# Will this change to a Trainium2 kernel pass its check?

The kernel runs 3 model parts in a row (t5enc, olmod, granited) on the 8 cores of one Trainium2 chip. It is written with Tile and Bass and kept as a source tree under src/, which a build step joins into one file. The check builds it, runs it in the instruction-level simulator with the race detector on, and compares the outputs with a reference. The source before the change passes.

## The change

~~~diff
--- a/src/olmod/consts.py
+++ b/src/olmod/consts.py
@@ -18,7 +18,7 @@
 def build_rotation(k):
     nc = k.nc
     nc.vector.tensor_scalar(k.row_b[:, 1, 64:128], k.row_b[:, 1, 64:128], -1.0, None, ALU.mult)
-    ps = k.ps("b", [P, 6], F32)
+    ps = k.ps("early", [P, 6], F32)
     rows_to_columns(nc, ps, [k.row_b[:, i, :] for i in range(6)], k.const["ones"][0:1, 0:1])
     cols = k.sb("cols", [P, 6], F32)
     nc.vector.tensor_copy(cols[:], ps[:])
--- a/src/olmod/inputs.py
+++ b/src/olmod/inputs.py
@@ -1,7 +1,7 @@
 from src.common.stream import KIB, Load, LoadList, by_partition, row
 from src.common.types import BF16, D, P
 from src.olmod.config import B, DC, FL, HD, HL, NG, NJ, NL
-PIECE = 4 * KIB
+PIECE = 8 * KIB
 def load_list(k):
     k.kc, k.vc, k.wg, k.wu = [], [], [None] * DC, [None] * DC
     k.wd, k.wd_tiles = [[None] * 4 for _ in range(2)], [[], []]
@@ -48,14 +48,9 @@
     for f in range(n):
         cols = t[:, f, :].rearrange("p (n q k) -> p n q k", n=2, q=2)
         k.wd[half][f0 + f] = [[cols[:, n, q, :] for q in range(2)] for n in range(2)]
-    return Load(t, _down_rows(k)[half][:, f0 : f0 + n, :], piece=4 * KIB)
+    return Load(t, _down_rows(k)[half][:, f0 : f0 + n, :])
 def _down(k):
     return [_down_blocks(k, "down", half, f0, 2) for half, f0 in ((0, 0), (0, 2), (1, 0))]
 def _last_down(k):
-    loads = [_down_blocks(k, "down_f", 1, 2, 1)]
-    last = [k.sb("down_q", [P, 2, 512], BF16, slot=q) for q in range(2)]
-    cut = _down_rows(k)[1][:, 3, :].rearrange("p (n q k) -> p n q k", n=2, q=2)
-    k.wd_tiles[1] += last
-    k.wd[1][3] = [[last[q][:, n, :] for q in range(2)] for n in range(2)]
-    return loads + [Load(last[q], cut[:, :, q, :]) for q in range(2)]
+    return [_down_blocks(k, "down_f", 1, f, 1) for f in (2, 3)]
 
--- a/src/olmod/plan.py
+++ b/src/olmod/plan.py
@@ -4,36 +4,36 @@
 PAGE = 4096
 def _pages(span):
     return [span.at + PAGE * g for g in range(span.size // PAGE)]
-_KEYS = _pages(A) + _pages(K)
+_KEYS = _pages(A) + [s.at + PAGE * i for s in (I, N, M) for i in range(2)]
 _VALUES = _pages(L) + _pages(D) + _pages(A)
+_E = K.at + 16384
 assert len(_KEYS) == len(_VALUES) == NG
 PLACES = {
     "wqkv": places(8192, I.at, N.at, M.at),
     "k": places(PAGE, *_KEYS),
     "v": places(PAGE, *_VALUES),
-    "kt": places(PAGE, *(s.at + PAGE * i for s in (I, N, M) for i in range(2))),
-    "wo": place(I.at, 8192),
+    "kt": place(K.at, PAGE, 6),
+    "wo": place(M.at, 8192),
     "z_mine": place(I.at + PAGE, PAGE),
-    "gate": places(8192, K.at, K.at + 16384, L.at, D.at),
-    "up": places(8192, K.at + 8192, M.at, L.at + 8192, A.at),
+    "gate": places(8192, I.at, K.at, L.at, D.at),
+    "up": places(8192, N.at, K.at + 8192, L.at + 8192, A.at),
     "down": places(8192, A.at + 8192, A.at + 16384, F.at),
-    "down_f": place(I.at, PAGE),
-    "down_q": place(B.at + 2 * PAGE, 2048, 2),
+    "down_f": places(PAGE, M.at, M.at + PAGE),
     "sg": place(B.at + 3 * PAGE, PAGE),
     "x1n": place(D.at, PAGE),
     "res": place(D.at + PAGE, 2048),
     "xn": place(J.at, PAGE),
     "gains": place(S.end - 1024, 1024),
     "d_mine": place(E.at + 3072, 544),
-    "e": place(N.at, 4352),
-    "et": place(N.at + 4352, 3264),
-    "x1t": place(N.at, 1536),
-    "mt_all": place(N.at + 1536, 1536),
-    "junk": place(N.at + 3072, 256, 2),
-    "hidt": place(N.at + 3584, 384, 2),
+    "e": place(_E, 4352),
+    "et": place(_E + 4352, 3264),
+    "x1t": place(_E, 1536),
+    "mt_all": place(_E + 1536, 1536),
+    "junk": place(_E + 3072, 256, 2),
+    "hidt": place(_E + 3584, 384, 2),
 }
 PLACES |= pack(
-    [C.whole], {"ss_all": 384, "a_all": 4096, "b_all": 4160, "z_all": 4096, "d_all": 2080, "a_mine": 512, "b_mine": 544, "ss_m": 32}
+    [C.whole], {"a_all": 4096, "b_all": 4160, "z_all": 4096, "d_all": 2080, "a_mine": 512, "b_mine": 544, "ss_m": 32}
 )
 PLACES |= pack(
     [(J.at + PAGE, J.end), Q.whole, H.whole],
@@ -46,7 +46,7 @@
 PLACES |= pack(
     [(O.at, O.at + 3072), (S.at, S.end - 1024)],
     {
-        "xt": 1536, "sq": 384, "ss_mine": 384, "qkg": 768, "vn": 512, "ss_row": 32, "ss_junk": 384, "scales": 32, "mx": 32, "m": 32,
+        "xt": 1536, "sq": 384, "ss_mine": 384, "ss_all": 384, "qkg": 768, "vn": 512, "ss_row": 32, "ss_junk": 384, "scales": 32, "mx": 32, "m": 32,
         "nb": 32, "sums": 32, "den": 32, "diag_den": 384, "rden": 384, "mixt": 192, "ss_a": 32, "r_a": 32, "diag": 96,
         "ss_parts": 32, "hid": (1024, 2),
     },
@@ -54,5 +54,6 @@
 BANKS = {
     "tp": (7, 5, 6),
     "b": (0, 1, 2, 3, 4),
+    "early": (6, 4, 7, 5),
 }
 
--- a/src/olmod/qkv.py
+++ b/src/olmod/qkv.py
@@ -12,13 +12,13 @@
 def project_qk(k):
     nc = k.nc
     wq, wk = k.wqkv[:2]
-    k.ps_qk = k.ps("b", [P, 2 * HL, B], F32)
+    k.ps_qk = k.ps("early", [P, 2 * HL, B], F32)
     for t, w in enumerate((wq, wk)):
         for h in range(HL):
             accumulate(nc, k.ps_qk[:, HL * t + h, :], [(w[:, c, h * HD : (h + 1) * HD], k.xt[:, c, :]) for c in range(DC)])
     sq = k.sb("sq", [P, 2 * HL, B], BF16)
     nc.scalar.activation(sq[:], k.ps_qk[:], ACT.Square)
-    ps_ss = k.ps("b", [1, 2, B], F32)
+    ps_ss = k.ps("early", [1, 2, B], F32)
     sum_partitions(nc, ps_ss[:], [sq[:, h::HL, :] for h in range(HL)], k.const["ones"][:, 0:1])
     k.ss_mine = k.sb("ss_mine", [1, 2 * B], F32)
     nc.vector.tensor_copy(k.ss_mine[:], ps_ss[:].rearrange("o t b -> o (t b)"))
@@ -26,7 +26,7 @@
     nc = k.nc
     qkg = k.sb("qkg", [P, 2 * HL, B], F32)
     nc.vector.tensor_tensor(qkg[:], k.ps_qk[:], k.gqk.unsqueeze(2).to_broadcast([P, 2 * HL, B]), ALU.mult)
-    ps = k.ps("b", [P, 2 * HL, B], F32)
+    ps = k.ps("early", [P, 2 * HL, B], F32)
     accumulate(nc, ps[:], [(k.rot[:], qkg[:])])
     heads = lambda h: ps[:, h : h + HL, :].rearrange("p h b -> p b h")
     n = B // NR
--- a/src/olmod/stages.py
+++ b/src/olmod/stages.py
@@ -14,8 +14,9 @@
 def alloc_x(k):
     k.xn = k.sb("xn", [B, CORES, NL], BF16)
     k.x = k.xn[:].rearrange("b r n -> b (r n)")
+    k.ss_all = k.sb("ss_all", [CORES, 2 * B], F32)
+    k.v_dram = k.nc.dram_tensor("v_new_rows", [B, NL], BF16)
 def alloc_landing(k):
-    k.ss_all = k.sb("ss_all", [CORES, 2 * B], F32)
     k.a_all = k.sb("a_all", [B, CORES, NL], BF16)
     k.b_all = k.sb("b_all", [B, CORES, ROW], F32)
     k.z_all = k.sb("z_all", [B, CORES, NL], BF16)
@@ -23,8 +24,7 @@
     k.nc.gpsimd.memset(k.d_all[:], 0.0)
     k.ss_m = k.sb("ss_m", [ROWS2, 1], F32)
     k.nc.gpsimd.memset(k.ss_m[:], 1.0)
-    k.landing = [k.ss_all, k.a_all, k.b_all, k.z_all, k.d_all]
-    k.v_dram = k.nc.dram_tensor("v_new_rows", [B, NL], BF16)
+    k.landing = [k.a_all, k.b_all, k.z_all, k.d_all]
 def alloc_sends(k):
     k.a_mine, k.b_mine = k.sb("a_mine", [B, NL], BF16), k.sb("b_mine", [B, ROW], F32)
     k.hid = [k.sb("hid", [B, HC], BF16) for _ in range(2)]
@@ -33,25 +33,25 @@
 def project(k):
     transpose_x(k)
     project_qk(k)
+    project_v(k)
+    k.loads.take(6)
     k.exchange.stack_row(k.ss_all, k.ss_mine)
+def rotate(k):
+    build_rotation(k)
+    rotate_qk(k)
 def attend(k, idle):
-    build_rotation(k)
-    kt = {0: keys_transpose(k, 0)}
-    rotate_qk(k)
+    kt = {}
     for g in range(NG):
-        if g:
-            kt[g] = keys_transpose(k, g)
-        if g < 6 or g == 9:
+        kt[g] = keys_transpose(k, g)
+        if g < 6 or g in (9, 11):
             k.loads.take()
         if g == 2:
             open_scores(k)
-        if g == NT - 1:
-            project_v(k)
         if g % NT == 0 and g:
             scores(k, g // NT - 1, kt)
     row_scales(k)
     scores(k, NR - 1, kt)
-    k.loads.take(2)
+    k.loads.take()
     softmax(k)
     idle("part 2")
     transpose_weights(k)
@@ -70,9 +70,8 @@
     output_projection(k)
     ex.gather_rows(k.b_all, k.b_mine, B)
     residual_on_pe(k)
-    idle("part 4", "part 5")
     k.loads.take()
-    idle("first loads")
+    idle("part 4", "part 5", "first loads")
     first_residual(k)
     idle("constants")
     k.nc.scalar.preload_act_table_set("silu_and_others")
--- a/src/schedule.py
+++ b/src/schedule.py
@@ -29,12 +29,12 @@
     t5enc_output.alloc_outputs(enc)
     olmod.alloc_x(olmo)
     beside = lambda late: olmo.loads.take(1 if late else 8, behind=enc.last_mm)
-    t5enc.feed_forward(enc, olmo.xn, beside, lambda rows: first_rows(enc, olmo, rows))
+    amid = lambda: olmod.project(olmo), lambda: olmod.rotate(olmo)
+    t5enc.feed_forward(enc, [olmo.xn, olmo.ss_all], beside, lambda rows: first_rows(enc, olmo, rows), amid)
     late = idle_work(enc, gran)
     idle = lambda *names: [late.pop(name)() for name in names]
     encoder_to_olmo(enc, olmo)
     granited_inputs.load_small(gran)
-    olmod.project(olmo)
     olmod.attend(olmo, idle)
     olmod.feed_forward(olmo, idle)
     olmo_to_granite(olmo, gran, idle)
@@ -60,7 +60,7 @@
 def encoder_to_olmo(enc, olmo):
     olmod.alloc_landing(olmo)
     t5enc_output.open_outputs(enc, olmo.landing)
-    olmo.loads.take(12)
+    olmo.loads.take(6)
     for n in range(2):
         t5enc_output.send_output(enc, n)
     olmod_consts.build_late_constants(olmo)
--- a/src/t5enc/output.py
+++ b/src/t5enc/output.py
@@ -4,7 +4,7 @@
 from src.common.types import BF16, CORES, D, F32, P
 from src.t5enc.config import DC, FT, OUTPUT_PIECES, T, TH, TT
 COLS = 512
-DOWN_BANKS = ((4, 5, 6, 7), (4, 5, 6, 7), (5, 6, 7, 5), (1, 2, 3, 5), (1, 5, 6, 7), (1, 5, 6, 7))
+DOWN_BANKS = ((4, 5, 6, 7), (4, 5, 7, 4), (5, 6, 7, 5), (2, 3, 4, 1), (2, 5, 6, 7), (2, 5, 6, 7))
 def alloc_outputs(k):
     k.yall = k.nc.dram_tensor("t5enc_rows", [T, CORES - 1, DC], BF16)
     k.zall, k.yown, k.leaving = [], [], {}
@@ -52,8 +52,8 @@
             shares = [(ident[:], k.zall[n][:, r, m::2]) for r in range(CORES)]
             last = accumulate(k.nc, acc[:, m, :], [*shares, (k.x1res[:, m, n * P : (n + 1) * P], ident[:])])
         pipe.signal(last, "added")
-        pipe.wait(k.nc.vector, "added")
-        pipe.signal(k.nc.vector.tensor_copy(own[:].rearrange("t (q m) -> t m q", m=2), acc[:]), "rows")
+        pipe.wait(k.nc.scalar, "added")
+        pipe.signal(k.nc.scalar.copy(own[:].rearrange("t (q m) -> t m q", m=2), acc[:]), "rows")
     k.yown.append(own)
     return own
 def send_output(k, n):
--- a/src/t5enc/plan.py
+++ b/src/t5enc/plan.py
@@ -59,6 +59,6 @@
     "tot": (7,),
     "ffn": (0, 1, 2, 3),
     "down": tuple(range(8)),
-    "rows": (4, 4, 1, 1, 7, 6),
+    "rows": (4, 4, 0, 1, 0, 1),
 }
 
--- a/src/t5enc/stages.py
+++ b/src/t5enc/stages.py
@@ -99,10 +99,10 @@
     ffn_matmuls(k, 0, 1, "u", second[1], (0,))
     rstd_chain(k, 0)
     k.exchange.close()
-def feed_forward(k, landing, beside, first_rows):
+def feed_forward(k, landing, beside, first_rows, amid):
     k.hid = [[None] * FT for _ in range(2)]
     k.x1all[1] = k.sb("x1all", [P, 2, CORES, HALF], BF16, slot=1)
-    k.exchange.open([k.x1all[1], k.ssall[1], *alloc_sums(k, 2), landing], sends=6)
+    k.exchange.open([k.x1all[1], k.ssall[1], *alloc_sums(k, 2), *landing], sends=7)
     first, second = k.first_ffn
     ffn_matmuls(k, 0, 0, "g", first[0], (1,))
     k.loads.take(behind=k.last_mm)
@@ -133,8 +133,10 @@
     gate_up_whole(k, 1, 1)
     first_rows(sum_part(k, 0))
     gate_up_whole(k, 1, 2)
+    amid[0]()
     down_part(k, 1)
     gate_up_whole(k, 1, 3)
+    amid[1]()
     sum_part(k, 1)
     gate_up_whole(k, 1, 4)
     k.exchange.close()
~~~

## Review

The change moves OLMo projection and rotation into the encoder feed-forward and rearranges SBUF places and PSUM banks. This look is to find which places the plan gives in the spans A, K, I, N, M and the others.

~~~text
$ cat -n src/olmod/plan.py | sed -n '1,60p'
1	from src.common.arena import pack, place, places
2	from src.common.spans import A, B, C, D, E, F, H, I, J, K, L, M, N, O, Q, S
3	from src.olmod.config import NG
4	PAGE = 4096
5	def _pages(span):
6	    return [span.at + PAGE * g for g in range(span.size // PAGE)]
7	_KEYS = _pages(A) + _pages(K)
8	_VALUES = _pages(L) + _pages(D) + _pages(A)
9	assert len(_KEYS) == len(_VALUES) == NG
10	PLACES = {
11	    "wqkv": places(8192, I.at, N.at, M.at),
12	    "k": places(PAGE, *_KEYS),
13	    "v": places(PAGE, *_VALUES),
14	    "kt": places(PAGE, *(s.at + PAGE * i for s in (I, N, M) for i in range(2))),
15	    "wo": place(I.at, 8192),
16	    "z_mine": place(I.at + PAGE, PAGE),
17	    "gate": places(8192, K.at, K.at + 16384, L.at, D.at),
18	    "up": places(8192, K.at + 8192, M.at, L.at + 8192, A.at),
19	    "down": places(8192, A.at + 8192, A.at + 16384, F.at),
20	    "down_f": place(I.at, PAGE),
21	    "down_q": place(B.at + 2 * PAGE, 2048, 2),
22	    "sg": place(B.at + 3 * PAGE, PAGE),
23	    "x1n": place(D.at, PAGE),
24	    "res": place(D.at + PAGE, 2048),
25	    "xn": place(J.at, PAGE),
26	    "gains": place(S.end - 1024, 1024),
27	    "d_mine": place(E.at + 3072, 544),
28	    "e": place(N.at, 4352),
29	    "et": place(N.at + 4352, 3264),
30	    "x1t": place(N.at, 1536),
31	    "mt_all": place(N.at + 1536, 1536),
32	    "junk": place(N.at + 3072, 256, 2),
33	    "hidt": place(N.at + 3584, 384, 2),
34	}
35	PLACES |= pack(
36	    [C.whole], {"ss_all": 384, "a_all": 4096, "b_all": 4160, "z_all": 4096, "d_all": 2080, "a_mine": 512, "b_mine": 544, "ss_m": 32}
37	)
38	PLACES |= pack(
39	    [(J.at + PAGE, J.end), Q.whole, H.whole],
40	    {
41	        "zeros": 1024, "ident_f": 512, "ones_f": 512, "row_b": 1536, "row_g": 1024, "kt_new": 3072, "v_new": 3072,
42	        "mask_b": 1280, "qm": 768, "rot": 512, "perm": 192, "cols": 32,
43	    },
44	)
45	PLACES |= pack([(E.at + 3072 + 544, E.end)], {"perm_f": 384, "mask_a": 64, "eps": 32})
46	PLACES |= pack(
47	    [(O.at, O.at + 3072), (S.at, S.end - 1024)],
48	    {
49	        "xt": 1536, "sq": 384, "ss_mine": 384, "qkg": 768, "vn": 512, "ss_row": 32, "ss_junk": 384, "scales": 32, "mx": 32, "m": 32,
50	        "nb": 32, "sums": 32, "den": 32, "diag_den": 384, "rden": 384, "mixt": 192, "ss_a": 32, "r_a": 32, "diag": 96,
51	        "ss_parts": 32, "hid": (1024, 2),
52	    },
53	)
54	BANKS = {
55	    "tp": (7, 5, 6),
56	    "b": (0, 1, 2, 3, 4),
57	}
~~~

The plan shows the old places but offsets are given relative to spans. Hazards: spans J, Q, H, O and S used earlier than before, banks 4 to 7 in early, exchange slots and sends. Which offsets and sizes do the spans have?

~~~text
$ cat -n src/common/spans.py | sed -n '1,60p'
1	from dataclasses import dataclass
2	@dataclass(frozen=True)
3	class Span:
4	    at: int
5	    size: int
6	    @property
7	    def end(self):
8	        return self.at + self.size
9	    @property
10	    def whole(self):
11	        return self.at, self.end
12	_NEXT = [0]
13	def _span(size):
14	    at = _NEXT[0]
15	    _NEXT[0] += size
16	    return Span(at, size)
17	A = _span(24576)
18	B = _span(20480)
19	C = _span(16384)
20	D = _span(8192)
21	E = _span(4096)
22	F = _span(24576)
23	G = _span(12288)
24	H = _span(3072)
25	I = _span(8192)
26	J = _span(6144)
27	K = _span(24576)
28	L = _span(16384)
29	M = _span(12288)
30	N = _span(8192)
31	O = _span(6144)
32	Q = _span(10752)
33	S = _span(5984)
34	SHARED = _span(512)
35	SBUF_BYTES = 212832
36	assert _NEXT[0] == SBUF_BYTES, _NEXT
~~~

Next to the span table, this look is to find which encoder tiles lie in those spans and which banks the encoder uses.

~~~text
$ cat -n src/t5enc/plan.py | sed -n '1,66p'
1	from src.common.arena import pack, place, places
2	from src.common.spans import A, B, C, D, E, F, G, H, I, J, K, M, N, O, Q, S
3	from src.t5enc.config import FT, HALF, T, TT, ZW
4	_QKV = C.at + 4096
5	_MIX = F.at
6	assert J.end == K.at == _MIX + 54272
7	PLACES = {
8	    "xraw": place(A.at, 24576),
9	    "mixall": place(A.at, 12288, 2),
10	    "xgT": place(B.at, 24576),
11	    "wd": place(B.at, 20480),
12	    "wk": place(_QKV, 4096, 2),
13	    "wq": place(_QKV + 8192, 4096, 2),
14	    "wv": place(_QKV + 16384, 8192),
15	    "x1all": places(12288, M.at, C.at),
16	    "gs": place(_QKV + 8192, 4 * HALF, 2),
17	    "us": place(_QKV + 11264, 4 * HALF, 2),
18	    "ge": place(_QKV + 14336, 4 * HALF, 2),
19	    "hid": place(G.at, 2 * HALF, 2 * FT),
20	    "z": places(4096, G.at + 8192, M.at + 8192),
21	    "zall": place(F.at, 4096, TT),
22	    "yown": place(E.at, 512, TT),
23	    "kT": place(_MIX, 3072),
24	    "qT": place(_MIX + 3072, 3072),
25	    "v": place(_MIX + 6144, 3072),
26	    "Z": place(_MIX + 9216, 2 * ZW, 4),
27	    "SB": place(_MIX + 20480, 4 * T, 3),
28	    "P": place(_MIX + 29696, 2 * T, 4),
29	    "PT": place(_MIX + 35840, 4 * TT * HALF, 2),
30	    "warm": place(_MIX + 20480, 1024),
31	    "junk": place(_MIX + 23552, 1536),
32	    "junk2": place(_MIX + 35840, 1536),
33	    "Rh": place(H.at, 3072),
34	    "wg": place(K.at, 20480),
35	    "wu": place(K.at + 20480, 15360),
36	    "wu_late": place(K.at + 35840, 5120),
37	    "wo": place(N.at, 8192),
38	}
39	PLACES |= pack(
40	    [(O.at, S.end)],
41	    {
42	        "xsl": 3072, "x1res": 3072, "mix": 3072, "x1g": 3072, "R": 3072, "sq": (768, 2), "flip": 256, "gT": 64, "gT2": 32,
43	        "gv": 256, "gv2": 512, "ss": 96, "ms": 32, "rstd": 32, "rstdh": 32, "hi": (32, 2), "lo": (32, 2), "mhalf": 32,
44	        "total": 32, "ssown": 1536, "ssall0": 1536, "nmax": (32, 4), "rsum": (32, 4), "probe": 32, "newton": (32, 3),
45	    },
46	)
47	assert PLACES["sq"].slots[-1] + 768 == Q.end and D.end == E.at and G.end == H.at
48	PLACES["ssall"] = places(1536, *PLACES.pop("ssall0").slots, *PLACES["R"].slots)
49	BANKS = {
50	    "warm": (2,),
51	    "gains": (3, 4),
52	    "R": (4, 5),
53	    "kq0": (0, 1, 2, 3),
54	    "xT": (4, 5, 6, 7),
55	    "acc": (7, 6),
56	    "S": (0, 2),
57	    "PT": (4, 5),
58	    "ss": (6, 4),
59	    "tot": (7,),
60	    "ffn": (0, 1, 2, 3),
61	    "down": tuple(range(8)),
62	    "rows": (4, 4, 1, 1, 7, 6),
63	}
~~~

The OLMo plan does not show when its tiles are made. This look is to find the order of the encoder feed-forward and where the new amid callbacks fall in it.

~~~text
$ cat -n src/t5enc/stages.py | sed -n '84,150p'
84	        oproj_part(k, 0, m, 0)
85	        oproj_part(k, 0, m, 1)
86	        finish_x1(k, 0, m)
87	        step(10 + m)
88	    square_sums(k, 0)
89	    mix(k, 0, 1)
90	    k.Rh = k.sb("Rh", [P, T], F32)
91	    u[10].transpose()
92	    u[11].normalize()
93	    first, second = k.first_ffn = ffn_banks(k, 0), ffn_banks(k, 1)
94	    ffn_matmuls(k, 0, 0, "g", first[0], (0,))
95	    ffn_matmuls(k, 0, 1, "g", second[0], (0,))
96	    u[11].transpose()
97	    ffn_matmuls(k, 0, 0, "u", first[1], (0,))
98	    mix(k, 1, 1)
99	    ffn_matmuls(k, 0, 1, "u", second[1], (0,))
100	    rstd_chain(k, 0)
101	    k.exchange.close()
102	def feed_forward(k, landing, beside, first_rows):
103	    k.hid = [[None] * FT for _ in range(2)]
104	    k.x1all[1] = k.sb("x1all", [P, 2, CORES, HALF], BF16, slot=1)
105	    k.exchange.open([k.x1all[1], k.ssall[1], *alloc_sums(k, 2), landing], sends=6)
106	    first, second = k.first_ffn
107	    ffn_matmuls(k, 0, 0, "g", first[0], (1,))
108	    k.loads.take(behind=k.last_mm)
109	    ffn_matmuls(k, 0, 0, "u", first[1], (1,))
110	    gate_up(k, 0, 1, (1,), second)
111	    rstd_spread(k, 0)
112	    ffn_hidden(k, 0, 0, *first)
113	    ffn_hidden(k, 0, 1, *second)
114	    for m in range(2):
115	        for pair in range(2):
116	            oproj_part(k, 1, m, pair)
117	        finish_x1(k, 1, m)
118	    third = gate_up(k, 0, 2, (0,))
119	    square_sums(k, 1)
120	    gate_up(k, 0, 2, (1,), third)
121	    ffn_hidden(k, 0, 2, *third)
122	    beside(False)
123	    gate_up_whole(k, 0, 3)
124	    gate_up_whole(k, 0, 4)
125	    beside(True)
126	    last = ffn_banks(k, 0)
127	    ffn_matmuls(k, 1, 0, "g", last[0])
128	    rstd_chain(k, 1)
129	    ffn_matmuls(k, 1, 0, "u", last[1])
130	    rstd_spread(k, 1)
131	    ffn_hidden(k, 1, 0, *last)
132	    down_part(k, 0)
133	    gate_up_whole(k, 1, 1)
134	    first_rows(sum_part(k, 0))
135	    gate_up_whole(k, 1, 2)
136	    down_part(k, 1)
137	    gate_up_whole(k, 1, 3)
138	    sum_part(k, 1)
139	    gate_up_whole(k, 1, 4)
140	    k.exchange.close()
~~~

The OLMo plan does not show how stages follow each other. This look is to find the order of encoder, OLMo and loads in the schedule.

~~~text
$ cat -n src/schedule.py | sed -n '1,80p'
1	from src.common.consts import build_shared
2	from src.common.handover import columns_to_rows
3	from src.common.program import Layer, Program
4	from src.granited import consts as granited_consts
5	from src.granited import inputs as granited_inputs
6	from src.granited import plan as granited_plan
7	from src.granited import stages as granited
8	from src.granited.config import GATHERED, START
9	from src.olmod import consts as olmod_consts
10	from src.olmod import inputs as olmod_inputs
11	from src.olmod import output as olmod_output
12	from src.olmod import plan as olmod_plan
13	from src.olmod import stages as olmod
14	from src.t5enc import inputs as t5enc_inputs
15	from src.t5enc import output as t5enc_output
16	from src.t5enc import plan as t5enc_plan
17	from src.t5enc import stages as t5enc
18	def run(tc, stack, ins, outs):
19	    program = Program(tc, stack)
20	    enc = Layer(program, "t5enc", t5enc_plan.PLACES, t5enc_plan.BANKS, ins, outs[0])
21	    olmo = Layer(program, "olmod", olmod_plan.PLACES, olmod_plan.BANKS, ins, outs[1])
22	    gran = Layer(program, "granited", granited_plan.PLACES, granited_plan.BANKS, ins, outs[2])
23	    enc.loads, olmo.loads, gran.loads = t5enc_inputs.load_list(enc), olmod_inputs.load_list(olmo), granited_inputs.load_list(gran)
24	    stack.enter_context(tc.manual_schedule())
25	    build_shared(program)
26	    t5enc.start(enc)
27	    t5enc.open_attention(enc)
28	    t5enc.attend(enc)
29	    t5enc_output.alloc_outputs(enc)
30	    olmod.alloc_x(olmo)
31	    beside = lambda late: olmo.loads.take(1 if late else 8, behind=enc.last_mm)
32	    t5enc.feed_forward(enc, olmo.xn, beside, lambda rows: first_rows(enc, olmo, rows))
33	    late = idle_work(enc, gran)
34	    idle = lambda *names: [late.pop(name)() for name in names]
35	    encoder_to_olmo(enc, olmo)
36	    granited_inputs.load_small(gran)
37	    olmod.project(olmo)
38	    olmod.attend(olmo, idle)
39	    olmod.feed_forward(olmo, idle)
40	    olmo_to_granite(olmo, gran, idle)
41	    gran.loads.beside = t5enc_output.store_outputs(enc, enc.nc.sync)
42	    granited.run(gran, olmo.res)
43	    assert not late, list(late)
44	    for layer in (enc, olmo, gran):
45	        layer.loads.close()
46	def idle_work(enc, gran):
47	    return t5enc_output.late_parts(enc) | {
48	        "first loads": lambda: (t5enc_output.settle_sums(enc), gran.loads.take(START)),
49	        "constants": lambda: granited.prepare(gran),
50	        "rotations": lambda: granited_consts.build_rotations(gran),
51	        "first keys": lambda: granited.while_scattered(gran),
52	        "more keys": lambda: granited.while_gathered(gran),
53	        "settle": lambda: t5enc_output.settle_outputs(enc),
54	    }
55	def first_rows(enc, olmo, rows):
56	    columns_to_rows(enc.exchange, olmo.xn, rows)
57	    olmod_inputs.load_rows(olmo)
58	    olmod_consts.build_constants(olmo)
59	    olmod_consts.build_attention_constants(olmo)
60	def encoder_to_olmo(enc, olmo):
61	    olmod.alloc_landing(olmo)
62	    t5enc_output.open_outputs(enc, olmo.landing)
63	    olmo.loads.take(12)
64	    for n in range(2):
65	        t5enc_output.send_output(enc, n)
66	    olmod_consts.build_late_constants(olmo)
67	    enc.nc.scalar.preload_act_table_set("natural_log_exp_and_others")
68	    olmod.alloc_sends(olmo)
69	def olmo_to_granite(olmo, gran, idle):
70	    packed = olmod.finish(olmo, idle)
71	    gran.loads.take(GATHERED, behind=packed)
72	    granited.open_layers(gran)
73	    olmod_output.store(olmo, olmo.nc.scalar)
~~~

The last looks gave span sizes, encoder places, and the feed-forward order: project now stands before down_part 1, rotate after gate_up_whole 3. The plans show that places are built by pack and place from the arena module. This look is to find how pack fills ranges.

~~~text
$ cat -n src/common/arena.py | sed -n '1,80p'
1	import math
2	from dataclasses import dataclass
3	import concourse.bass as bass
4	from src.common.spans import SHARED
5	from src.common.types import P, size_of
6	BANK_BYTES = 2048
7	BANKS = 8
8	@dataclass(frozen=True)
9	class Place:
10	    slots: tuple
11	    size: int
12	def place(at, size, slots=1):
13	    return Place(tuple(at + i * size for i in range(slots)), size)
14	def places(size, *at):
15	    return Place(at, size)
16	def pack(spans, sizes):
17	    spans, out = [list(s) for s in spans], {}
18	    for name, size in sizes.items():
19	        size, slots = size if isinstance(size, tuple) else (size, 1)
20	        size = -(-size // 32) * 32
21	        span = next((s for s in spans if s[1] - s[0] >= size * slots), None)
22	        assert span, f"no room for {name} ({size} x {slots}): {spans}"
23	        out[name] = place(span[0], size, slots)
24	        span[0] += size * slots
25	    return out
26	class Arena:
27	    def __init__(self, tc, stack):
28	        self.sbuf = stack.enter_context(tc.tile_pool(name="arena", bufs=1))
29	        self.psum = stack.enter_context(tc.tile_pool(name="banks", bufs=1, space=bass.MemoryType.PSUM))
30	        self.made = 0
31	    def _label(self, name):
32	        self.made += 1
33	        return f"{name}_{self.made}"
34	    def sbuf_tile(self, name, shape, dtype, at):
35	        label = self._label(name)
36	        return self.sbuf.tile(shape, dtype, name=label, tag=label, offset=at)
37	    def psum_tile(self, name, shape, dtype, bank):
38	        label = self._label(name)
39	        return self.psum.tile(shape, dtype, name=label, tag=label, offset=bank * BANK_BYTES)
40	class Plan:
41	    def __init__(self, prefix, places, banks):
42	        self.prefix, self.places, self.banks, self.turn = prefix, places, banks, {}
43	        for name, p in places.items():
44	            assert all(at % 32 == 0 and 0 <= at and at + p.size <= SHARED.at for at in p.slots), (prefix, name, p)
45	    def take(self, kind, name, slot, n):
46	        if slot is None:
47	            slot = self.turn[kind, name] = (self.turn.get((kind, name), -1) + 1) % n
48	        return slot % n
49	    def sb(self, arena, name, shape, dtype, slot=None, skip=0):
50	        where = self.places[name]
51	        size = math.prod(shape[1:]) * size_of(dtype)
52	        assert shape[0] <= P and skip + size <= where.size, f"{self.prefix}.{name}: {skip} + {size} bytes in {where}"
53	        at = where.slots[self.take("sb", name, slot, len(where.slots))] + skip
54	        return arena.sbuf_tile(f"{self.prefix}_{name}", shape, dtype, at)
55	    def ps(self, arena, name, shape, dtype, slot=None):
56	        ring = self.banks[name]
57	        size = math.prod(shape[1:]) * size_of(dtype)
58	        bank = ring[self.take("ps", name, slot, len(ring))]
59	        assert bank * BANK_BYTES + size <= BANKS * BANK_BYTES, f"{self.prefix}.{name}: bank {bank} + {size} bytes"
60	        return arena.psum_tile(f"{self.prefix}_ps_{name}", shape, dtype, bank)
~~~

The arena module does bump packing. This look is to find how exchange opens landing tiles, counts sends and closes.

~~~text
$ cat -n src/common/exchange.py | sed -n '1,80p'
1	import concourse.bass as bass
2	from src.common.peers import FAR_ENGINES, peers_of, rank_of
3	from src.common.types import CORES, ENG, GROUPS
4	SLOTS = "R p f -> S p R f"
5	STACK = "R p f -> S (R p) f"
6	SCATTER = "R p (S f) -> S p R f"
7	RING = 48
8	def halves(t, n, first=0):
9	    return lambda half: t[first + n * half : first + n * (half + 1)]
10	def _whole(tiles):
11	    return [t[:] for t in tiles]
12	class Exchange:
13	    def __init__(self, tc):
14	        self.tc = tc
15	        self.cc = self.guard = None
16	        self.sends = self.used = self.opened = 0
17	        self.parts = []
18	    def open(self, landing, sends, stream=None):
19	        assert self.cc is None
20	        sems = sends if self.opened else RING
21	        self.guard = self.tc.collective(replica_groups=GROUPS, shared_outs=_whole(landing), sems=sems, stream=stream)
22	        self.cc = self.guard.__enter__()
23	        self.sends, self.used, self.opened = sends, 0, self.opened + 1
24	    def ready(self, landing):
25	        self.cc.wait_entry_barrier(synchronizes=_whole(landing))
26	    def close(self):
27	        assert self.used == self.sends, (self.used, self.sends)
28	        self.guard.__exit__(None, None, None)
29	        self.cc = self.guard = None
30	    def _sem(self):
31	        self.used += 1
32	        return self.cc.sems[self.used - 1]
33	    def gather(self, every, mine, pattern=SLOTS):
34	        sem = self._sem()
35	        inc = self.cc.remote_dma_broadcast_einops(every, mine, remote_sem=sem, repeat=pattern)
36	        self.cc.wait_inc(sem, inc, acquire=[every])
37	    def scatter(self, every, mine, pattern=SCATTER):
38	        sem = self._sem()
39	        inc = self.cc.remote_dma_broadcast_einops(every, mine, remote_sem=sem, rearrange=pattern)
40	        self.cc.wait_inc(sem, inc, acquire=[every])
41	    def _send(self, arm, sem, targets, rows, read=None):
42	        transfers = []
43	        for pa, engine, source, target in targets:
44	            to = bass.Dst(target, rid=pa.rid, pnc=pa.pnc, write_sem=sem.sem)
45	            form = bass.DmaForm("packet", rows=rows)
46	            transfers.append(bass.RemoteDMATransfer(dma_engine_mask=1 << engine, pieces=[([bass.Src(source)], [to])], forms=[form]))
47	        self.cc.remote_dma_fused(transfers, local_sem=read)
48	    def pairs(self, every, source, target, rows=32, apart=False):
49	        sem, read = self._sem(), self._sem() if apart else None
50	        for arm in self.tc.SwitchCoreId([ENG.Pool], n=128):
51	            mine = rank_of(arm)
52	            peers = enumerate(peers_of(arm))
53	            sends = [(pa, e, source(peer, h), target(mine, h)) for peer, (pa, engines) in peers for h, e in enumerate(engines)]
54	            self._send(arm, sem, sends, rows, read)
55	        self.cc.wait_inc(sem, 2 * CORES, acquire=[every[:]])
56	        return read
57	    def left(self, read, source):
58	        self.cc.wait_inc(read, 2 * CORES, acquire_for_writing=[source[:]], block_collective=True)
59	    def scatter_rows(self, every, mine, n):
60	        half, width = n // 2, mine.shape[1] // CORES
61	        part = lambda peer, h: halves(mine, half)(h)[:, width * peer : width * (peer + 1)]
62	        return self.pairs(every, part, lambda rank, h: halves(every, half)(h)[:, rank, :], min(half, 32), apart=True)
63	    def gather_pairs(self, every, source, target, rows=32):
64	        self.pairs(every, lambda peer, half: source(half), target, rows)
65	    def gather_rows(self, every, mine, n):
66	        half = n // 2
67	        self.gather_pairs(every, halves(mine, half), lambda rank, h: halves(every, half)(h)[:, rank, :], rows=half)
68	    def stack_row(self, every, mine):
69	        n = mine.shape[1] // 2
70	        part = lambda t, h: t[:, n * h : n * (h + 1)]
71	        self.gather_pairs(every, lambda h: part(mine, h), lambda rank, h: part(every[rank : rank + 1, :], h), rows=1)
72	    def to_rank0(self, target, mine):
73	        if not self.parts:
74	            self.far, self.read = self._sem(), self._sem()
75	        self.parts.append(mine)
76	        rows = mine.shape[0] // len(FAR_ENGINES)
77	        cuts = [(e, slice(rows * i, rows * (i + 1))) for i, e in enumerate(FAR_ENGINES)]
78	        for arm in self.tc.SwitchCoreId([ENG.Pool], n=128):
79	            rank = rank_of(arm)
80	            if rank:
~~~

The exchange takes one semaphore per gather; the first block gets 48 of them, each later block as many as its sends. The plan lines put rot in span H, where Rh lies. Which tile reads Rh in the feed-forward is asked here.

~~~text
$ cat -n src/t5enc/ffn.py | sed -n '1,25p'
1	from src.common.activation import gated
2	from src.common.matmul import accumulate
3	from src.common.types import ACT, BF16, CORES, F32, P
4	from src.t5enc.config import FT, HALF
5	def ffn_banks(k, j):
6	    return [k.ps("ffn", [P, HALF], F32, slot=2 * j + i) for i in range(2)]
7	def ffn_matmuls(k, half, j, which, acc, parts=(0, 1)):
8	    def weights(i):
9	        if which == "g":
10	            return k.wg[:, i, j::FT]
11	        return k.wu[:, i, j::FT] if i < 12 else k.wu_late[:, i - 12, j::FT]
12	    for m in parts:
13	        pairs = [(weights(2 * r + m), k.x1all[half][:, m, r, :]) for r in range(CORES)]
14	        k.last_mm = accumulate(k.nc, acc[:], pairs, start=m == 0, stop=m == 1)
15	def ffn_hidden(k, half, j, gate, up):
16	    scratch = [k.sb(name, [P, HALF], F32)[:] for name in ("ge", "gs", "us")]
17	    hid = k.hid[half][j] = k.sb("hid", [P, HALF], BF16, slot=FT * half + j)
18	    gated(k.nc, hid[:], gate[:], up[:], ACT.Gelu_apprx_tanh, scratch, k.Rh[:, half * HALF : (half + 1) * HALF])
19	def gate_up(k, half, j, parts=(0, 1), accs=None):
20	    accs = accs or ffn_banks(k, j)
21	    for which, acc in zip("gu", accs):
22	        ffn_matmuls(k, half, j, which, acc, parts)
23	    return accs
24	def gate_up_whole(k, half, j):
25	    ffn_hidden(k, half, j, *gate_up(k, half, j))
~~~

The ffn lines show Rh read for every hidden tile, also after rotate, while rot goes to H by pack; its offset comes from the order of sizes. Open too: ss_all overlaps xsl in span O. Does the encoder oproj read xsl after the exchange opens?

~~~text
$ cat -n src/t5enc/oproj.py | sed -n '1,24p'
1	from src.common.matmul import accumulate
2	from src.common.types import ACT, ALU, BF16, CORES, F32, P
3	from src.t5enc.config import HALF, TH
4	def oproj_part(k, half, m, pair):
5	    if pair == 0:
6	        k.y1[half, m] = k.ps("acc", [P, HALF], F32)
7	    acc = k.y1[half, m]
8	    parts = [(k.wo[:, 2 * r + pair, m::2], k.mixall[half][:, pair, r, :]) for r in range(CORES)]
9	    k.last_mm = accumulate(k.nc, acc[:], parts, start=pair == 0, stop=False)
10	    if pair == 1:
11	        for i in range(TH):
12	            rows = (k.xsl[:, half * TH + i, m::2], k.const["ident"][:])
13	            accumulate(k.nc, acc[:, i * P : (i + 1) * P], [rows], start=False, stop=i == TH - 1)
14	def finish_x1(k, half, m):
15	    nc = k.nc
16	    acc = k.y1[half, m]
17	    cols = slice(half * HALF, (half + 1) * HALF)
18	    own = k.x1g[:, m, cols]
19	    nc.vector.tensor_scalar(out=own, in0=acc[:], scalar1=k.gT2[:, m : m + 1], scalar2=None, op0=ALU.mult)
20	    k.exchange.gather(k.x1all[half][:, m, :, :], own)
21	    sq = k.sb("sq", [P, HALF], BF16, slot=m)
22	    nc.scalar.activation(sq[:], acc[:], ACT.Square)
23	    nc.scalar.copy(k.x1res[:, m, cols], acc[:])
24	    k.sq[half, m] = sq
~~~

It does: oproj_part at src/t5enc/oproj.py 12 reads xsl for half 1 after the exchange opened, and ss_all sits at O plus 2304 (1536 + 384 + 384) inside xsl at O to O plus 3072. Whether trace order binds an entry signal that waits for a later read is open. This look asks what the docs say on manual_schedule.

~~~text
$ grep -rnE '[Mm]anual[ _]schedule|Deadlock detected|shared_outs' docs/trainium-docs/programming-models
(library or docs, not printed)
~~~

Manual schedule keeps the written order per engine. Packing gives J 2048 and Q 10752 bytes full, so rot, perm and cols start at H (H to H plus 736), inside Rh of 3072. Which engines and operands does gated use on Rh?

~~~text
$ cat -n src/common/activation.py | sed -n '1,18p'
1	from src.common.types import ACT, ALU, AX
2	def row_max(nc, out, scores, **kw):
3	    nc.vector.tensor_reduce(out=out, in_=scores, axis=kw.pop("axis", AX.X), op=ALU.max, **kw)
4	def exp_rows(nc, out, scores, shift, sums=None, scale=1.0):
5	    kw = {} if sums is None else {"accum_out": sums}
6	    nc.scalar.activation(out, scores, ACT.Exp, bias=shift, scale=scale, **kw)
7	def scale_rows(nc, out, rows, factor):
8	    nc.vector.tensor_scalar(out=out, in0=rows, scalar1=factor, scalar2=None, op0=ALU.mult)
9	def gated(nc, out, gate, up, act, scratch, scale=None):
10	    active, *scaled = scratch
11	    if scale is not None:
12	        nc.vector.tensor_tensor(out=scaled[0], in0=gate, in1=scale, op=ALU.mult)
13	        gate = scaled[0]
14	    nc.scalar.activation(active, gate, act)
15	    if scale is not None:
16	        nc.vector.tensor_tensor(out=scaled[1], in0=up, in1=scale, op=ALU.mult)
17	        up = scaled[1]
18	    nc.vector.tensor_tensor(out=out, in0=active, in1=up, op=ALU.mult)
~~~

The rules for written order still miss their detail. This look asks whether a first write that needs bytes freed only by a later instruction stops the compile.

~~~text
$ cat -n docs/trainium-docs/programming-models/02-tile.md | sed -n '182,212p'
(library or docs, not printed)
~~~

Answers: gated reads Rh on the vector engine, and the manual page says that a slot freed only by a later instruction of the same engine stops the compile. Lines 81 to 92 of exchange.py stay open. Question: what does the check of the changed kernel report?

## Verdict

1. rotate moves before sum_part(1) and gate_up_whole(1, 4) in src/t5enc/stages.py; before, it ran in attend, after the feed-forward had ended.
2. src/olmod/plan.py packs J (2048 bytes: zeros 1024, ident_f 512, ones_f 512) and Q (10752: row_b 1536, row_g 1024, kt_new 3072, v_new 3072, mask_b 1280, qm 768) full. So rot 512, perm 192 and cols 32 lie in H, on H to H + 736. Rh is H to H + 3072.
3. ffn_hidden passes Rh to gated, which reads it with nc.vector. gate_up_whole(1, 4) is written after rotate. Tile gives cols its first write after the last use of Rh, but nc.vector must copy cols first (build_rotation) in the manual order. The wait is for a later instruction of the same engine. Also, the rotation matmul waits for rot ahead of the PE matmuls of tile 4.
4. ss_all (O + 2304) lies in xsl, read by oproj_part(1). Pool's entry signal likely waits for PE there, without a cycle in the lines read.
5. Banks: ps_qk holds 6; down 1 uses 4, 5, 7, sum 1 uses 4, ffn 0 to 3. No clash.
6. Open: late banks 0 and 1 of sums 2 to 5. The cycle of step 3 weighs most: the build likely stops with a deadlock.

Forecast: deadlock.

## The check

~~~text
tile_stack_t5enc_olmod_granited.py: 49 modules, 2352 lines
E   concourse.bass_interp.DeadlockException: Deadlock detected!
E   Tile olmod_v_419_2613 (needed by I-9358, InstRemoteWaitInc from src/common/stream.py:37) is waiting for a slot of tag 'olmod_v_419' (without tag= or offset=, a tile's tag is its name) of pool 'arena' (bufs=1); live tiles on the bytes of that tag's free slots: t5enc_wu_82_573.
E   Tile olmod_cols_398_2516 (needed by I-2517, InstTensorCopy from src/olmod/consts.py:24) is waiting for a slot of tag 'olmod_cols_398' (without tag= or offset=, a tile's tag is its name) of pool 'arena' (bufs=1); live tiles on the bytes of that tag's free slots: t5enc_Rh_261_1465.
E   If tiles on the same bytes must be live at the same time, give one of them other bytes, for example with offset= or a larger ring window.
Core 0 deadlocked waiting for tile slot olmod_v_419_2613 (space=SB, bytes=524288, tag=Some("olmod_v_419_arena_95")) in I-9358
Core 0 deadlocked waiting for tile slot olmod_cols_398_2516 (space=SB, bytes=4096, tag=Some("olmod_cols_398_arena_95")) in I-2517
(cores stuck: [0]; every core's waits and its program are in check.log)
1 failed
~~~

## Finding the cause

The check confirms the predicted cycle: olmod_cols waits for t5enc_Rh at the copy of src/olmod/consts.py line 24. A cure may move rot and cols to other bytes. This look is to list lines of src that name gqk, rot or cols tiles, to find how long they live.

~~~text
$ grep -rnE '\.gqk|\bk\.rot\b|"rot"|"cols"|ssall|\.hid\b|ss_mine' src
src/olmod/stages.py:30:    k.hid = [k.sb("hid", [B, HC], BF16) for _ in range(2)]
src/olmod/stages.py:38:    k.exchange.stack_row(k.ss_all, k.ss_mine)
src/olmod/stages.py:97:    ex.settle(k.ss_mine, k.a_mine, k.b_mine, k.z_mine)
src/olmod/mlp.py:17:    gated(k.nc, k.hid[half][:], ps[:B, :], ps[64 : 64 + B, :], ACT.Silu, [k.sg[:, half, :]])
src/olmod/mlp.py:20:    transposes(k.nc, tp, columns(k.hid[half], FH), k.const["ident"])
src/olmod/consts.py:23:    cols = k.sb("cols", [P, 6], F32)
src/olmod/consts.py:25:    k.gqk = cols[:, 2:6]
src/olmod/consts.py:26:    k.rot = k.sb("rot", [P, P], F32)
src/olmod/consts.py:28:    rotation(nc, k.rot[:], k.ident_f[:], swaps, cols[:, 0:1], cols[:, 1:2])
src/olmod/plan.py:42:        "mask_b": 1280, "qm": 768, "rot": 512, "perm": 192, "cols": 32,
src/olmod/plan.py:49:        "xt": 1536, "sq": 384, "ss_mine": 384, "ss_all": 384, "qkg": 768, "vn": 512, "ss_row": 32, "ss_junk": 384, "scales": 32, "mx": 32, "m": 32,
src/olmod/qkv.py:23:    k.ss_mine = k.sb("ss_mine", [1, 2 * B], F32)
src/olmod/qkv.py:24:    nc.vector.tensor_copy(k.ss_mine[:], ps_ss[:].rearrange("o t b -> o (t b)"))
src/olmod/qkv.py:28:    nc.vector.tensor_tensor(qkg[:], k.ps_qk[:], k.gqk.unsqueeze(2).to_broadcast([P, 2 * HL, B]), ALU.mult)
src/olmod/qkv.py:30:    accumulate(nc, ps[:], [(k.rot[:], qkg[:])])
src/t5enc/stages.py:42:    k.ssall = [k.sb("ssall", [CORES, 2, HALF], BF16, slot=h) for h in range(2)]
src/t5enc/stages.py:43:    k.exchange.open([*k.mixall, k.x1all[0], k.ssall[0]], sends=7)
src/t5enc/stages.py:103:    k.hid = [[None] * FT for _ in range(2)]
src/t5enc/stages.py:105:    k.exchange.open([k.x1all[1], k.ssall[1], *alloc_sums(k, 2), *landing], sends=7)
src/t5enc/norm.py:57:    k.exchange.gather(flat(k.ssall[half]), flat(own), STACK)
src/t5enc/norm.py:61:        rows = [k.ssall[half][:, c, i * P : (i + 1) * P] for c in range(2)]
src/t5enc/output.py:28:        pipe.done("summed", *k.hid[half], k.wd)
src/t5enc/output.py:35:            hidden = [(k.hid[half][j][:, i * P : (i + 1) * P], k.wd[:, j, cols]) for j in range(FT)]
src/t5enc/plan.py:44:        "total": 32, "ssown": 1536, "ssall0": 1536, "nmax": (32, 4), "rsum": (32, 4), "probe": 32, "newton": (32, 3),
src/t5enc/plan.py:48:PLACES["ssall"] = places(1536, *PLACES.pop("ssall0").slots, *PLACES["R"].slots)
src/t5enc/ffn.py:17:    hid = k.hid[half][j] = k.sb("hid", [P, HALF], BF16, slot=FT * half + j)
~~~

Lines 81 to 92 of src/common/exchange.py were still open, and the send of ss_mine now belongs to the block before. This look is to find what settle and settle_rank0 do with a tile sent in a closed block.

~~~text
$ cat -n src/common/exchange.py | sed -n '72,92p'
72	    def to_rank0(self, target, mine):
73	        if not self.parts:
74	            self.far, self.read = self._sem(), self._sem()
75	        self.parts.append(mine)
76	        rows = mine.shape[0] // len(FAR_ENGINES)
77	        cuts = [(e, slice(rows * i, rows * (i + 1))) for i, e in enumerate(FAR_ENGINES)]
78	        for arm in self.tc.SwitchCoreId([ENG.Pool], n=128):
79	            rank = rank_of(arm)
80	            if rank:
81	                pa, _ = next(iter(peers_of(arm)))
82	                self._send(arm, self.far, [(pa, e, mine[cut, :], target(rank)[cut, :]) for e, cut in cuts], rows, self.read)
83	    def settle_rank0(self, every):
84	        n = len(self.parts) * len(FAR_ENGINES)
85	        for arm in self.tc.SwitchCoreId([ENG.Pool], n=128):
86	            if rank_of(arm):
87	                self.cc.wait_inc(self.read, n, acquire_for_writing=self.parts, block_collective=True)
88	            else:
89	                self.cc.wait_inc(self.far, n * (CORES - 1), acquire=[every])
90	    def settle(self, *sources):
91	        for t in sources:
92	            self.tc.nc.gpsimd.memset(t[0:1, 0:1], 0.0)
~~~

The message names two stuck tiles, olmod_v after t5enc_wu and olmod_cols after t5enc_Rh. This look is to find in the applied plan where rot, cols and the small tiles stand now.

~~~text
$ cat -n src/olmod/plan.py | sed -n '20,59p'
20	    "down": places(8192, A.at + 8192, A.at + 16384, F.at),
21	    "down_f": places(PAGE, M.at, M.at + PAGE),
22	    "sg": place(B.at + 3 * PAGE, PAGE),
23	    "x1n": place(D.at, PAGE),
24	    "res": place(D.at + PAGE, 2048),
25	    "xn": place(J.at, PAGE),
26	    "gains": place(S.end - 1024, 1024),
27	    "d_mine": place(E.at + 3072, 544),
28	    "e": place(_E, 4352),
29	    "et": place(_E + 4352, 3264),
30	    "x1t": place(_E, 1536),
31	    "mt_all": place(_E + 1536, 1536),
32	    "junk": place(_E + 3072, 256, 2),
33	    "hidt": place(_E + 3584, 384, 2),
34	}
35	PLACES |= pack(
36	    [C.whole], {"a_all": 4096, "b_all": 4160, "z_all": 4096, "d_all": 2080, "a_mine": 512, "b_mine": 544, "ss_m": 32}
37	)
38	PLACES |= pack(
39	    [(J.at + PAGE, J.end), Q.whole, H.whole],
40	    {
41	        "zeros": 1024, "ident_f": 512, "ones_f": 512, "row_b": 1536, "row_g": 1024, "kt_new": 3072, "v_new": 3072,
42	        "mask_b": 1280, "qm": 768, "rot": 512, "perm": 192, "cols": 32,
43	    },
44	)
45	PLACES |= pack([(E.at + 3072 + 544, E.end)], {"perm_f": 384, "mask_a": 64, "eps": 32})
46	PLACES |= pack(
47	    [(O.at, O.at + 3072), (S.at, S.end - 1024)],
48	    {
49	        "xt": 1536, "sq": 384, "ss_mine": 384, "ss_all": 384, "qkg": 768, "vn": 512, "ss_row": 32, "ss_junk": 384, "scales": 32, "mx": 32, "m": 32,
50	        "nb": 32, "sums": 32, "den": 32, "diag_den": 384, "rden": 384, "mixt": 192, "ss_a": 32, "r_a": 32, "diag": 96,
51	        "ss_parts": 32, "hid": (1024, 2),
52	    },
53	)
54	BANKS = {
55	    "tp": (7, 5, 6),
56	    "b": (0, 1, 2, 3, 4),
57	    "early": (6, 4, 7, 5),
58	}
~~~

The lines showed rot and cols made in build_rotation and read last in rotate_qk, and settle as a gpsimd memset. Slot ssall 0 is S + 3040 to S + 4576, read by rstd_chain(0). Question of this run: does the kernel build and pass with rot at S + 3072 and cols at S + 3584?

The message names olmod_cols, needed by the copy at src/olmod/consts.py 24, and live t5enc_Rh on its bytes. src/olmod/plan.py packs cols and rot into H, from H.at to H.at + 736, and Rh is 3072 bytes from H.at. The change calls rotate by amid[1]() before gate_up_whole(1, 4) in src/t5enc/stages.py; this call set it off. That last tile still reads Rh by nc.vector in gated, behind the cols copy of nc.vector in the manual order. PE is held too: its rotation matmul, which reads rot, stands before the matmuls of tile 4. So cols waits for Rh, Rh for its last read, and that read for cols. The stop of olmod_v on t5enc_wu follows, since wu is read by the held matmuls of tile 4.

~~~diff
--- a/src/olmod/plan.py
+++ b/src/olmod/plan.py
@@ -24,6 +24,8 @@
     "res": place(D.at + PAGE, 2048),
     "xn": place(J.at, PAGE),
     "gains": place(S.end - 1024, 1024),
+    "rot": place(S.at + 3072, 512),
+    "cols": place(S.at + 3584, 32),
     "d_mine": place(E.at + 3072, 544),
     "e": place(_E, 4352),
     "et": place(_E + 4352, 3264),
@@ -39,7 +41,7 @@
     [(J.at + PAGE, J.end), Q.whole, H.whole],
     {
         "zeros": 1024, "ident_f": 512, "ones_f": 512, "row_b": 1536, "row_g": 1024, "kt_new": 3072, "v_new": 3072,
-        "mask_b": 1280, "qm": 768, "rot": 512, "perm": 192, "cols": 32,
+        "mask_b": 1280, "qm": 768, "perm": 192,
     },
 )
 PLACES |= pack([(E.at + 3072 + 544, E.end)], {"perm_f": 384, "mask_a": 64, "eps": 32})
~~~

The build should no longer stop at cols, since the ssall 0 tile on those bytes had its last read in rstd_chain(0), and hid on them is written only after rotate_qk. The check likely passes; the late banks of the row sums remain the open risk.

~~~text
tile_stack_t5enc_olmod_granited.py: 49 modules, 2354 lines
Relative error of output 0 in the simulator: 4.009e-03
Relative error of output 1 in the simulator: 6.346e-03
Relative error of output 2 in the simulator: 7.227e-03
1 passed
~~~

The fix was run again with one part left out at a time (lines of the changed kernel):
- src/olmod/plan.py:27: needed; without it: E   KeyError: 'cols'
- src/olmod/plan.py:42: needed; without it: E   concourse.bass_interp.DeadlockException: Deadlock detected!

## Why

The change calls rotate through amid[1]() before gate_up_whole(1, 4) in src/t5enc/stages.py. In src/olmod/plan.py, cols and rot were packed into span H, on bytes of the encoder's Rh. The nc.vector copy into cols (src/olmod/consts.py, line 24) waits for Rh to end, while gated still reads Rh on nc.vector for the last hidden tile, written after that copy. The build stopped with "Deadlock detected!", naming olmod_cols and the live t5enc_Rh. With rot at S.at + 3072 and cols at S.at + 3584 the check passed; without the edit of line 42 it deadlocked again. The runs do not separate rot from cols, nor vector order from PE order. Here, cols and rot on Rh's bytes held with the rotation written after Rh's last read and failed with it written before; on other bytes the earlier place held.

Read before the verdict: src/olmod/plan.py:1-60, src/common/spans.py:1-60, src/t5enc/plan.py:1-66, src/t5enc/stages.py:84-150, src/schedule.py:1-80, src/common/arena.py:1-80, src/common/exchange.py:1-80, src/t5enc/ffn.py:1-25, src/t5enc/oproj.py:1-24, src/common/activation.py:1-18, docs/trainium-docs/programming-models/02-tile.md:182-212.
